# Will this change to a Trainium2 kernel pass its check?

The kernel runs 3 model parts in a row (retnet, hunyuan, clip) on the 8 cores of one Trainium2 chip. It is written with Tile and Bass and kept as a source tree under src/, which a build step joins into one file. The check builds it, runs it in the instruction-level simulator with the race detector on, and compares the outputs with a reference. The source before the change passes.

## The change

~~~diff
--- a/src/hunyuan/ffn.py
+++ b/src/hunyuan/ffn.py
@@ -5,6 +5,7 @@
 from src.common.norm import centred, feature_sum, rsqrt_ln
 from src.common.order import scoped
 from src.hunyuan.config import D, HALF, HT, KT, NT, OWN, RUN, SL
+FIRST_PIECE = 3
 HALVES = 2
 @scoped
 def centre(L):
@@ -76,12 +77,14 @@
     dst = L.hid[:, ht, 3 * hf:3 * hf + 3, :].rearrange("p i (r j) -> p r i j", r=8)
     nc.scalar.activation(dst, u[:].rearrange("p r (i j) -> p r i j", j=16), ACT.Gelu_apprx_tanh, bias=L.bup[:, ht:ht + 1])
 @scoped
-def up_first(L, meanwhile):
+def up_first(L, between, meanwhile):
     ups = [L.bank("up", [128, 8, HALF]) for _ in range(HT)]
     for kt in range(KT):
         for ht in range(HT):
             product(L.nc, ups[ht][:], [up_pair(L, 0, ht, kt)], opens=kt == 0, closes=kt == KT - 1)
-    meanwhile()
+        if kt == FIRST_PIECE - 1:
+            between(L)
+    meanwhile(L)
     for ht in range(HT):
         up_finish(L, ups[ht], 0, ht)
 @scoped
--- a/src/hunyuan/layer.py
+++ b/src/hunyuan/layer.py
@@ -10,7 +10,7 @@
     text_bias, text_copy, text_norm, text_scale, text_share, text_turn, turn_mix2,
 )
 from src.hunyuan.ffn import (
-    COLUMNS, HALVES, alloc_ffn, centre, deviation, down_columns, down_finish, down_matmul, gate_rows, hand_rows, own_gate,
+    COLUMNS, FIRST_PIECE, HALVES, alloc_ffn, centre, deviation, down_columns, down_finish, down_matmul, gate_rows, hand_rows, own_gate,
     move_gate, parts_sent, prepare_up, residual_rows, send_part, split_gate, up_first, up_second,
 )
 from src.hunyuan.loads import load_attention, load_cross, load_down, load_ffn
@@ -87,7 +87,7 @@
     load_ffn(L)
 def second_norm(L, open_next):
     centre(L)
-    for i, (k0, k1) in enumerate(((0, 3), (3, KT))):
+    for i, (k0, k1) in enumerate(((0, FIRST_PIECE), (FIRST_PIECE, KT))):
         L.block.broadcast(L.cAll[0][:, :, k0:k1, :], L.cT[:, 0, k0:k1, :], f"c{i}", repeat="R p m t -> S p R m t")
     deviation(L)
     L.block.broadcast(L.rall[:], L.rstd[:], "rall", repeat="R p t -> S p R t")
@@ -99,12 +99,13 @@
     alloc_ffn(L)
     L.warm_pe(6, 4)
     prepare_up(L)
+    up_first(L, gate, residual_rows)
+def gate(L):
     finish_mod(L, 5)
     split_gate(L)
     for g in (0, 4, 8):
         gate_rows(L, g)
     own_gate(L)
-    up_first(L, lambda: residual_rows(L))
 def open_last(L, landing, slots):
     L.recv = [L.tile("recv", [128, 8, SL], BF) for _ in range(NT)]
     L.block = L.exchange.open([*L.recv, *landing], numbered(part=NT, sent=HALVES) + slots, reads=NT, stream="last")
--- a/src/hunyuan/plan.py
+++ b/src/hunyuan/plan.py
@@ -8,7 +8,7 @@
 """
 ORDER_OUTPUT = "km0 km1 gain share f2 base w73 mix0 w71 mix1 o0 o1 o2 load"
 ORDER_CROSS = """
-cq0 bco cq1 cn0 mod3 cq2 cn1 cs0 cq3 cn2 cs1 cT0 cs2 w22 cv0 cn3 cT1 f3 cs3 w32 cv1 cT2 w22 mT0 cv2 cT3
-co0 cv3 mT1 co1 mT2 mod5 co2
+cq0 bco cq1 cn0 mod3 cq2 cn1 cs0 cq3 cn2 cs1 cT0 cs2 w22 cv0 cn3 cT1 cs3 w32 cv1 cT2 w22 mT0 cv2 cT3
+co0 cv3 mT1 co1 mT2 f3 w41 co2 mod5
 """
 
~~~

## Review

The diff moves the gate work of mod 5 inside up_first and reorders ORDER_CROSS. This look asks how src/hunyuan/layer.py turns the tokens f3, w41 and mod5 into steps.

~~~text
$ cat -n src/hunyuan/layer.py | sed -n '1,80p'
1	from src.common.exchange import numbered
2	from src.common.handover import own_rows
3	from src.common.names import ACT, BF
4	from src.common.order import known_at_end, run_words
5	from src.common.planner import Cost, act, mm
6	from src.hunyuan.attn import alloc_attention, alloc_mix, exp_scores, first_max, max_row, score_max, share_mix, weigh_values
7	from src.hunyuan.config import D, E, H, HALF, HT, KT, M_TXT, NT, OWN, RUN, SL
8	from src.hunyuan.cross import (
9	    add_b_co, alloc_cross, co_part, cq_group, cq_norm, cross_scores, cross_turn, cross_values, text_gain, text_kv,
10	    text_bias, text_copy, text_norm, text_scale, text_share, text_turn, turn_mix2,
11	)
12	from src.hunyuan.ffn import (
13	    COLUMNS, HALVES, alloc_ffn, centre, deviation, down_columns, down_finish, down_matmul, gate_rows, hand_rows, own_gate,
14	    move_gate, parts_sent, prepare_up, residual_rows, send_part, split_gate, up_first, up_second,
15	)
16	from src.hunyuan.loads import load_attention, load_cross, load_down, load_ffn
17	from src.hunyuan.mod import LATE, finish_mod, part_mod2, share_late, share_mod2
18	from src.hunyuan.oproj import o_group, residual_base, turn_mix
19	from src.hunyuan.plan import ORDER_ATTENTION, ORDER_CROSS, ORDER_HEADS, ORDER_OUTPUT
20	from src.hunyuan.qkv import (
21	    alloc_qkv_phase, ln_apply, ln_stats, qk_bias, qk_norm, qk_rms, qk_turn, qkv_matmul, turn_tiles, v_bias, v_matmul,
22	)
23	from src.hunyuan.vectors import setup_constants, turn_head_vectors, turn_vectors
24	STEPS = {
25	    "t": turn_tiles, "s": ln_stats, "a": ln_apply, "q": qkv_matmul, "v": v_matmul, "z": qk_bias, "b": v_bias, "n": qk_rms,
26	    "m": qk_norm, "k": qk_turn, "h": turn_head_vectors,
27	    "own": lambda L: own_tokens(L), "part": lambda L, _: part_mod2(L), "mod": lambda L, i: share_mod2(L) if i == 2 else share_late(L, i), "e": first_max,
28	    "E": exp_scores, "V": weigh_values, "M": score_max, "R": max_row, "X": share_mix,
29	    "w": lambda L, bank, n: L.warm_pe(bank, n), "memT": text_turn, "memC": text_copy,
30	    "kv": text_kv, "kz": text_bias, "kn": text_norm, "km": text_scale, "vec": turn_vectors, "f": finish_mod, "base": residual_base, "mix": turn_mix,
31	    "gain": text_gain, "share": text_share,
32	    "o": lambda L, i: o_group(L, 4 * i),
33	    "cq": cq_group, "bco": add_b_co, "cn": cq_norm, "cs": cross_scores, "cT": cross_turn, "cv": cross_values,
34	    "load": load_cross, "sg": split_gate, "mT": turn_mix2, "co": co_part,
35	}
36	def early_exchanges(L):
37	    L.m2 = L.tile("m2", [128, 8, KT])
38	    return [L.m2], ["m2", "m2_read"]
39	def open_first(L):
40	    L.late = {i: L.tile(f"late{i}", [128, 8, n * KT]) for i, n in LATE.items()}
41	    L.Kall = L.tile("Kall", [128, 8, 2, M_TXT], BF)
42	    L.Vall = L.tile("Vall", [128, 8, 2, 2, E + 1], BF)
43	    L.mixg = [L.tile(f"mixg{hf}", [HALF, 8, SL], BF) for hf in range(2)]
44	    L.own = L.tile("own", [OWN, D], BF)
45	    landing = [*L.late.values(), L.Kall, L.Vall, *L.mixg, L.own]
46	    L.block = L.first = L.exchange.open(landing, ["m3", "m5", "own", "k", "v", "mix0", "mix1"], reads=1, stream="ffn")
47	def own_tokens(L):
48	    own_rows(L.block, L.own[:], L.x, "own", RUN)
49	    L.block.release("own")
50	def prepare(L):
51	    alloc_qkv_phase(L)
52	    setup_constants(L)
53	def heads(L, more):
54	    alloc_attention(L)
55	    run_words(L, ORDER_HEADS, STEPS | more)
56	def attention(L):
57	    nc = L.nc
58	    L.kc = L.tile("kc", [128, 2, M_TXT], BF)
59	    L.vc = L.tile("vc", [128, 2, 2, E + 1], BF)
60	    nc.gpsimd.memset(L.vc[:, :, :, E:E + 1], 1.0)
61	    nc.gpsimd.memset(L.kc[64:128, :, :], 0.0)
62	    L.xpT = L.tile("xpT", [128, KT, OWN])
63	    L.x1T = L.tile("x1T", [128, KT, OWN])
64	    L.x1b = L.tile("x1b", [128, KT, OWN], BF)
65	    L.mixT = L.tile("mixT", [128, KT, OWN], BF)
66	    alloc_mix(L)
67	    load_attention(L)
68	    with nc.named_scope("self_attention"):
69	        run_words(L, ORDER_ATTENTION, STEPS)
70	def output(L):
71	    L.nc.scalar.preload_act_table_set("natural_log_exp_and_others")
72	    run_words(L, ORDER_OUTPUT, STEPS)
73	def open_second(L):
74	    L.rstd = L.tile("rstd", [128, OWN])
75	    L.qc = L.tile("qc", [E, H, OWN], BF)
76	    L.cT = L.tile("cT", [128, 2, KT, HALF], BF)
77	    L.x2rows = L.tile("x2rows", [OWN, D], BF)
78	    L.rall = L.tile("rall", [128, 8, OWN])
79	    L.x2tok = L.tile("x2tok", [128, NT, SL], BF)
80	    L.cAll = [L.tile("cAll", [128, 8, KT, HALF], BF) for _ in range(2)]
~~~

This look asks what each function of src/hunyuan/ffn.py, which the diff changes, reads, writes and allocates.

~~~text
$ cat -n src/hunyuan/ffn.py | sed -n '1,80p'
1	import concourse.bass as bass
2	from src.common.handover import rows_to_dies
3	from src.common.matmul import accumulate, add_up, product, split, turn
4	from src.common.names import ACT, ALU, AX, BF, each
5	from src.common.norm import centred, feature_sum, rsqrt_ln
6	from src.common.order import scoped
7	from src.hunyuan.config import D, HALF, HT, KT, NT, OWN, RUN, SL
8	HALVES = 2
9	@scoped
10	def centre(L):
11	    nc = L.nc
12	    mean = L.bank("mean", [128, OWN])
13	    feature_sum(nc, mean[:], L.ones[:], [L.x2b[:, m, :] for m in range(KT)])
14	    for hf in range(2):
15	        ts = slice(HALF * hf, HALF * hf + HALF)
16	        centred(nc, L.cT[:, hf, :, :], mean[:, ts], L.x2T[:, :, ts], D)
17	@scoped
18	def deviation(L):
19	    nc = L.nc
20	    nc.vector.tensor_tensor(L.csq[:], L.cT[:], L.cT[:], ALU.mult)
21	    var = L.bank("var", [128, OWN])
22	    feature_sum(nc, var[:], L.ones[:], [L.csq[:, :, m, :] for m in range(KT)])
23	    rsqrt_ln(nc, L.rstd[:], var[:], 1.0 / D, L.eps)
24	def alloc_ffn(L):
25	    L.part = {}
26	    L.hid = L.tile("hid", [128, HT, NT, 128], BF)
27	    L.o = [area.tile("o", [128, SL], BF) for area in (L.areas["o_a"], L.areas["o_b"]) for _ in range(NT // 2)]
28	@scoped
29	def prepare_up(L):
30	    nc = L.nc
31	    s3, L.bup = L.tile("s3", [128, KT, 2], BF), L.tile("bup", [128, HT])
32	    split(nc, s3, L.modT[:, KT:2 * KT])
33	    bps = L.bank("bup", [128, HT, 2])
34	    for kt in range(KT):
35	        cols = [L.wup.row(kt)[:, 128 * ht:128 * ht + 128] for ht in range(HT)]
36	        accumulate(nc, [(bps[:, ht, :], w, s3[:, kt, :], ht == kt == 0, kt == KT - 1) for ht, w in enumerate(cols)])
37	        nc.vector.tensor_scalar(L.wup.row(kt), L.wup.row(kt), L.modT[:, 2 * KT + kt:2 * KT + kt + 1], None, ALU.mult)
38	    nc.vector.tensor_reduce(L.bup[:], bps[:], AX.X, ALU.add)
39	    nc.vector.tensor_tensor(L.bup[:], L.bup[:], L.vecT[:, L.vcol["b_up"]:L.vcol["b_up"] + HT], ALU.add)
40	def split_gate(L):
41	    L.gate = L.tile("gate", [128, D])
42	    L.m5 = L.tile("m5", [128, KT, 2], BF)
43	    split(L.nc, L.m5, L.modT[:, 3 * KT:4 * KT])
44	@scoped
45	def gate_rows(L, g):
46	    nc = L.nc
47	    n = min(4, KT - g)
48	    ps = L.bank("gate", [128, 4, 128])
49	    for i in range(n):
50	        product(nc, ps[:, i, :], [(L.m5[:, g + i, j:j + 1].to_broadcast([128, 128]), L.ident[:]) for j in range(2)])
51	    nc.scalar.copy(L.gate[:, 128 * g:128 * (g + n)], ps[:, 0:n, :].rearrange("p a b -> p (a b)"))
52	@scoped
53	def own_gate(L):
54	    pid = L.program.rank(L.nc.scalar)
55	    L.gsl = L.tile("gsl", [128, SL])
56	    L.nc.scalar.copy(L.gsl[:], L.gate[:, bass.ds(pid * SL, SL)])
57	@scoped
58	def residual_rows(L):
59	    nc = L.nc
60	    gb = L.tile("gb5", [128, KT])
61	    b0 = L.vcol["b_down"]
62	    nc.vector.tensor_tensor(gb[:], L.modT[:, 3 * KT:4 * KT], L.vecT[:, b0:b0 + KT], ALU.mult)
63	    xb = L.tile("xb", [128, KT, OWN], BF)
64	    nc.vector.tensor_tensor(xb[:], L.x2T[:], each(gb[:], OWN), ALU.add)
65	    for m0, m1 in ((0, 6), (6, KT)):
66	        tp = L.bank("x2", [128, 8, 128], BF)
67	        turn(nc, tp, [xb[:, m, :] for m in range(m0, m1)], L.ident)
68	        nc.scalar.copy(L.x2rows[:, 128 * m0:128 * m1], tp[0:OWN, 0:m1 - m0, :].rearrange("p a b -> p (a b)"))
69	    L.second.broadcast(L.x2tok[:], L.x2rows[:], "x2", rearrange="R (t j) (S n) -> S (R j) t n", sizes={"j": 16, "n": SL})
70	def up_pair(L, hf, ht, kt):
71	    return L.wup.row(kt)[:, 128 * ht:128 * ht + 128], L.cAll[hf][:, :, kt, :]
72	def up_finish(L, up, hf, ht):
73	    nc = L.nc
74	    u = L.scratch("u3", [128, 8, HALF])
75	    nc.vector.tensor_tensor(u[:], up[:], L.rall[:, :, HALF * hf:HALF * hf + HALF], ALU.mult)
76	    dst = L.hid[:, ht, 3 * hf:3 * hf + 3, :].rearrange("p i (r j) -> p r i j", r=8)
77	    nc.scalar.activation(dst, u[:].rearrange("p r (i j) -> p r i j", j=16), ACT.Gelu_apprx_tanh, bias=L.bup[:, ht:ht + 1])
78	@scoped
79	def up_first(L, meanwhile):
80	    ups = [L.bank("up", [128, 8, HALF]) for _ in range(HT)]
~~~

The ffn.py lines show up_first taking HT banks named up at line 80, gate_rows taking banks named gate at line 48 and residual_rows banks named x2 at line 66. Open hazards: banks shared between up and gate, and the moved f3 and mod5. The layer.py lines map the token f to finish_mod and mod to share_late for any number but 2, both from src/hunyuan/mod.py. This look asks what finish_mod and share_late read and write.

~~~text
$ cat -n src/hunyuan/mod.py | sed -n '1,80p'
1	from src.common.matmul import accumulate, product, split
2	from src.common.names import ACT, ALU, AX, BF
3	from src.common.order import scoped
4	from src.hunyuan.config import D, KT, SL
5	COLS = [slice(128 * j, 128 * j + 128) for j in range(KT)]
6	@scoped
7	def silu_cond(L):
8	    nc = L.nc
9	    c = L.bank("cond", [128, 2])
10	    product(nc, c[:, 0:1], [(L.cond[0:1, 0:128], L.ones[0:1, 0:1])])
11	    product(nc, c[0:48, 1:2], [(L.cond[0:1, 128:SL], L.ones[0:1, 0:1])])
12	    t = L.tile("silt", [128, 2])
13	    L.sil = L.tile("sil", [128, 2, 2], BF)
14	    nc.vector.memset(t[:], 0.0)
15	    nc.scalar.activation(t[:, 0:1], c[:, 0:1], ACT.Tanh, scale=0.5)
16	    nc.scalar.activation(t[0:48, 1:2], c[0:48, 1:2], ACT.Tanh, scale=0.5)
17	    nc.vector.tensor_scalar(t[:], t[:], 0.5, 0.5, ALU.mult, ALU.add)
18	    nc.vector.tensor_tensor(t[:, 0:1], t[:, 0:1], c[:, 0:1], ALU.mult)
19	    nc.vector.tensor_tensor(t[0:48, 1:2], t[0:48, 1:2], c[0:48, 1:2], ALU.mult)
20	    split(nc, L.sil, t[:])
21	def natural_log(L):
22	    L.nc.scalar.preload_act_table_set("natural_log_exp_and_others")
23	def mod_matmuls(L, pieces, cols, part, at_once=None):
24	    nc, n = L.nc, len(cols)
25	    ps = L.bank("mod", [128, len(pieces) * n, 2])
26	    for k, rows in ((0, 128), (1, 48)):
27	        slots = [(ps[:, i * n + j, :], w[k][:, c], L.sil[0:rows, k, :], i + j + k == 0, k == 1)
28	                 for i, w in enumerate(pieces) for j, c in enumerate(cols)]
29	        step = at_once if at_once and k == 0 else len(slots)
30	        for at in range(0, len(slots), step):
31	            accumulate(nc, slots[at:at + step])
32	            if step < len(slots):
33	                yield
34	    nc.vector.tensor_reduce(part, ps[:], AX.X, ALU.add)
35	@scoped
36	def mod_matvec(L, pieces, cols, part):
37	    for _ in mod_matmuls(L, pieces, cols, part):
38	        pass
39	def mod_finish(L, every, dst, bias):
40	    nc = L.nc
41	    nc.vector.tensor_reduce(dst, every.rearrange("p r t -> p t r"), AX.X, ALU.add)
42	    nc.vector.tensor_tensor(dst, dst, bias, ALU.add)
43	def mod01_tiles(L):
44	    L.m01 = L.tile("m01", [128, 8, 2 * KT])
45	    L.part01 = L.tile("part01", [128, 2 * KT])
46	    L.mod01 = L.tile("mod01", [128, 2 * KT])
47	def matmuls_mod01(L):
48	    return mod_matmuls(L, L.wm01, [slice(t, D, KT) for t in range(KT)], L.part01[:], at_once=2)
49	def share_mod01(L, block, matmuls):
50	    for _ in matmuls:
51	        pass
52	    block.broadcast(L.m01[:], L.part01[:], "m01", repeat="R p t -> S p R t")
53	def finish_mod01(L):
54	    mod_finish(L, L.m01[:], L.mod01[:], L.b01[:].rearrange("p i t -> p (i t)"))
55	    L.nc.vector.tensor_scalar(L.mod01[:, KT:], L.mod01[:, KT:], 1.0, None, ALU.add)
56	def part_mod2(L):
57	    L.part2 = L.tile("part2", [128, KT])
58	    mod_matvec(L, L.wm2, COLS, L.part2[:])
59	def share_mod2(L):
60	    L.rows_block.broadcast(L.m2[:], L.part2[:], "m2", read="m2_read", repeat="R p t -> S p R t")
61	def mod2_sent(L):
62	    L.rows_block.wait_reads("m2_read", 1, [L.part2])
63	LATE = {3: 2, 5: 1}
64	def share_late(L, i):
65	    part = L.tile(f"part{i}", [128, LATE[i] * KT])
66	    mod_matvec(L, L.wm[i], COLS, part[:])
67	    L.first.broadcast(L.late[i][:], part[:], f"m{i}", repeat="R p t -> S p R t")
68	def finish_mod(L, i):
69	    at = slice((i - 2) * KT, (i - 2 + LATE.get(i, 1)) * KT)
70	    mod_finish(L, L.m2[:] if i == 2 else L.late[i][:], L.modT[:, at], L.vecT[:, at])
~~~

The mod.py lines 25, 36 to 41 and 64 to 70 show share_late(5) taking a bank mod, a tile part5 and a broadcast on L.first under m5, with finish_mod(5) reducing late5 into modT. Which area does src/hunyuan/config.py give the tiles, and where are the bank names mapped?

~~~text
$ cat -n src/hunyuan/config.py | sed -n '1,80p'
1	from src.common.arena import Banks
2	from src.common.matmul import warm
3	from src.common.names import EVERY, F32
4	from src.common.program import Stages
5	T, D, H, E = 768, 1408, 16, 88
6	KT = D // 128
7	NT = T // 128
8	M_TXT, D_TXT = 256, 1024
9	HID = 6144 // 8
10	HT = HID // 128
11	SL = D // 8
12	OWN = T // 8
13	HALF = OWN // 2
14	RUN = 16
15	SCALE = 0.106600358
16	EPS = 1e-6
17	def input_shard_spec():
18	    cols, rows, vec = (None, EVERY), (EVERY, None), (EVERY,)
19	    return {
20	        "cond": cols, "w_mod": rows,
21	        "w_q": cols, "w_k": cols, "w_v": cols, "b_q": vec, "b_k": vec, "b_v": vec,
22	        "w_ck": cols, "w_cv": cols, "b_ck": vec, "b_cv": vec,
23	        "w_up": cols, "b_up": vec, "w_down": rows,
24	    }
25	AREA_OF = {
26	    "cond": "early", "b01": "early", "bqkv": "early", "sil": "early", "part01": "early",
27	    "hrows": "early", "m01": "m01", "mod01": "m01", "m2": "m2", "own": "own", "memx": "memx", "memT": "memT", "w_ck": "w_ck", "w_cv": "w_cv",
28	    "vrows": "vectors", "bckv": "vectors",
29	    "Kall": "kept_a", "Vall": "kept_a", "mixg": "kept_a", "kc": "kept_a", "vc": "kept_a", "x1T": "kept_a",
30	    "x1b": "kept_a", "mixT": "kept_a", "qT": "heads", "kT": "heads", "V": "heads", "hT": "hT",
31	    "qc": "second1", "cT": "second1", "x2rows": "second2", "rall": "second2", "x2tok": "x2tok", "cAll": "gathered",
32	    "mix2": "cross", "x2b": "cross", "csq": "cross", "gate": "gate", "hid": "hid", "xb": "xb", "recv": "recv",
33	    "part_a": "part", "part_b": "part_b", "part_c": "part_c", "gsl2": "gsl2",
34	    "": "kept_b",
35	}
36	ROTATING = {
37	    "xh": ("xn", 4), "pt": ("pt", 3), "mix": ("mix", 2), "u": ("kept_a", 2), "p": ("cross", 2), "cpt": ("cross", 2),
38	    "q2": ("cross", 2), "u3": ("u3", 3), "t4": ("t4", 1),
39	    **{name: ("kept_b", 2) for name in ("sq", "rec", "cneg", "crec")}, "lnst": ("kept_b", 3), "z": ("kept_b", 3),
40	    **{name: ("kept_b", 4) for name in ("ss", "zn", "neg", "negb")},
41	}
42	PLACED = "w_o_a w_o_b w_mod01 w_mod2 w_mod345 w_qkv w_cq w_co_a w_co_b w_up w_down o_a o_b"
43	class Layer(Stages):
44	    def __init__(self, program, ins, out):
45	        super().__init__(program, "hunyuan", ins, out, AREA_OF, ROTATING, PLACED.split())
46	        self.bank = Banks(self.arena, "hunyuan")
47	    def warm_pe(self, bank, n):
48	        warm(self.nc, self.arena.bank("warm", [128, 512], F32, bank)[:], self.wide[:, 0:128], self.wide[:], n)
~~~

The config.py lines 26 to 35 place gate in area gate, xb in xb, cT in second1, and m5, s3, bup, gsl and gb5 in kept_b; bank numbers are not there, and line 46 makes L.bank a Banks of src/common/arena.py. How do Arena, Banks, Ring and Area place tiles and banks?

~~~text
$ cat -n src/common/arena.py | sed -n '1,80p'
1	from src.common.memory import AREAS, BANKS, END
2	from src.common.names import F32
3	BANK = 2048
4	def size_of(shape, dtype):
5	    size = 4 if dtype == F32 else 2
6	    for n in shape[1:]:
7	        size *= n
8	    return -(-size // 32) * 32
9	class Arena:
10	    def __init__(self, tc, stack):
11	        self.sbuf = stack.enter_context(tc.sbuf_pool(name="arena", bufs=1))
12	        self.psum = stack.enter_context(tc.psum_pool(name="banks", bufs=1))
13	        self.serial = 0
14	    def at(self, name, shape, dtype, offset):
15	        assert offset + size_of(shape, dtype) <= END, name
16	        self.serial += 1
17	        return self.sbuf.tile(shape, dtype, name=f"{name}_{self.serial}", offset=offset)
18	    def bank(self, name, shape, dtype, b):
19	        self.serial += 1
20	        return self.psum.tile(shape, dtype, name=f"{name}_{self.serial}", offset=BANK * b)
21	class Banks:
22	    def __init__(self, arena, layer):
23	        self.arena, self.plan = arena, BANKS[layer]
24	        self.taken = dict.fromkeys(self.plan, 0)
25	    def __call__(self, name, shape, dtype=F32):
26	        k, self.taken[name] = self.taken[name], self.taken[name] + 1
27	        return self.arena.bank(name, shape, dtype, int(self.plan[name][k % len(self.plan[name])]))
28	class GivenBanks(Banks):
29	    given = ()
30	    def __call__(self, name, shape, dtype=F32):
31	        b, *self.given = self.given
32	        assert str(b) in self.plan[name], name
33	        return self.arena.bank(name, shape, dtype, b)
34	class Ring:
35	    def __init__(self, arena, name, first, size, n, shape, dtype):
36	        self.arena, self.name, self.first, self.size, self.n = arena, name, first, size, n
37	        self.shape, self.dtype, self.turn = shape, dtype, 0
38	    def next(self, shape=None, dtype=None):
39	        shape, dtype = shape or self.shape, dtype or self.dtype
40	        assert size_of(shape, dtype) <= self.size, self.name
41	        k, self.turn = self.turn, (self.turn + 1) % self.n
42	        return self.arena.at(self.name, shape, dtype, self.first + k * self.size)
43	class Area:
44	    def __init__(self, arena, name):
45	        self.arena, self.name = arena, name
46	        self.start, self.size = AREAS[name]
47	        self.used, self.rings = 0, {}
48	    def take(self, name, size, at=None):
49	        if at is None:
50	            at, self.used = self.used, self.used + size
51	        assert at + size <= self.size, (self.name, name, at, size, self.size)
52	        return self.start + at
53	    def tile(self, name, shape, dtype, at=None):
54	        return self.arena.at(name, shape, dtype, self.take(name, size_of(shape, dtype), at))
55	    def ring(self, name, shape, dtype, n, at=None, room=None):
56	        size = room or size_of(shape, dtype)
57	        return Ring(self.arena, name, self.take(name, n * size, at), size, n, shape, dtype)
58	    def turn(self, name, shape, dtype, n=2, room=None):
59	        if name not in self.rings:
60	            self.rings[name] = self.ring(name, shape, dtype, n, room=room)
61	        return self.rings[name].next(shape, dtype)
~~~

arena.py lines 21 to 27 rotate the bank digits of BANKS by calls per name, so the order of calls for different names does not change the numbers. Lines 1 and 23 take AREAS and BANKS from src/common/memory.py. Which banks do up, gate, x2, mod, bup and co hold?

~~~text
$ cat -n src/common/memory.py | sed -n '62,115p'
62	        fixed h.hT h.own h.heads h.w_ck h.memx h.m2 h.m01 h.xn h.x h.w_qkv h.memT h.early h.w_mod2 h.w_cv h.kept_a h.kept_b h.vectors""",
63	    "hunyuan attention": """
64	        fixed h.w_o_a h.own h.heads h.w_ck h.memx h.m2 h.m01 h.w_o_b h.pt h.mix h.w_mod345 h.memT h.w_cv h.kept_a h.kept_b h.vectors""",
65	    "hunyuan cross": "fixed h.w_o_a h.w_cq h.w_co_a h.w_co_b h.w_mod345 h.cross h.second1 h.second2 h.x2tok h.kept_a h.kept_b h.vectors h.gathered",
66	    "hunyuan up": """
67	        fixed h.w_up h.gathered h.part h.w_down h.gate h.hid h.recv h.t4 h.xb h.u3 h.second2 h.x2tok h.kept_b h.vectors
68	        h.o_a c.xn_a
69	        c.tokens_a c.w_qkv c.masks c.rows c.tokens_bc c.cols c.other c.w_o_first""",
70	    "hunyuan down": """
71	        fixed h.part_c h.gsl2 h.o_a h.o_b h.part h.w_down h.part_b h.hid h.recv h.t4 h.x2tok h.kept_b h.vectors
72	        c.h0 c.hid c.x c.mix c.own c.temp c.smask c.probs c.pt c.xn_a
73	        c.tokens_a c.w_qkv c.masks c.rows c.tokens_bc c.cols c.other c.w_o_first""",
74	    "clip start": """
75	        fixed h.o_a h.o_b c.xn c.tokens_a c.h0 c.hid c.x c.hm c.mix c.own c.cols c.other c.w_o_first c.w_qkv c.masks c.rows
76	        c.tokens_bc c.yall c.ha""",
77	    "clip": """
78	        fixed h.o_a h.o_b c.late c.ln c.h0 c.hid c.x c.hm c.mix c.own c.cols c.w_up c.w_down c.other c.smask c.pt c.probs
79	        c.y c.recv c.temp c.w_qkv c.masks c.rows c.w_o c.yall c.ha""",
80	}
81	def check(stage, names):
82	    full = {"r": "retnet", "h": "hunyuan", "c": "clip"}
83	    spans = [(*AREAS[".".join(full.get(part, part) for part in name.split("."))], name) for name in names.split()]
84	    spans.sort()
85	    for (at, size, name), (start, _, other) in zip(spans, [*spans[1:], (END, 0, "the end")]):
86	        assert at % 32 == 0 and at + size <= start, (stage, name, other)
87	for item in STAGES.items():
88	    check(*item)
89	BANKS = {
90	    "retnet": {
91	        "v_ps": "076000", "g_ps": "543226", "qk_ps": "212613", "st_ps": "27175724", "mix_ps": "045341", "mixT_ps": "534660",
92	        "o_ps": "175767", "x1_ps": "532323", "u_ps": "454545", "hidT_ps": "111113", "d_ps": "0270" + 4 * "0267" + "6734",
93	        "sum_ps": "7",
94	    },
95	    "hunyuan": {
96	        "cond": "4", "mod": "6055", "heads": "7", "tp": "012", "qk": "34", "vv": "56", "tq": "7", "first_max": "013501351701",
97	        "s": "017010101017017017", "st": "24", "pv": "6", "memT": "62", "kT": "6", "vectors": "0",
98	        "own": "12", "mixT": "3", "acc": "012", "cq": "01", "css": "2", "cs": "34730147", "ctp": "5", "cpv": "6", "m2T": "2",
99	        "co": "017", "mean": "3", "gate": "56", "var": "4", "bup": "7", "up": "012345", "x2": "67", "dn": "012345",
100	    },
101	    "clip": {"t": "120", "mm": "345", "s": "67"},
102	}
~~~

memory.py line 99 gives up the banks 0 to 5 and gate the banks 5 and 6, so gate_rows(0) and gate_rows(8) take bank 5 while ups[5] stands partly accumulated in it. Which docs lines say when a tile placed at an offset may be written?

~~~text
$ grep -rnE 'pool\.tile\(|tile\(.*offset|TileReleased|tile_release|implicit(ly)? release|last (use|access).*tile|older tile|slot wait' docs
(library or docs, not printed)
~~~

The docs result pointed to docs/trainium-docs/programming-models/02-tile.md line 48, the section on tile offsets. What does the section say of an older tile that is still used after a newer one on the same bytes was written?

~~~text
$ cat -n docs/trainium-docs/programming-models/02-tile.md | sed -n '14,76p'
(library or docs, not printed)
~~~

The 02-tile.md lines 46 to 64 say that the first write of a tile waits for the last use of earlier written tiles on its bytes. Does src/ keep program order on each engine or let the scheduler reorder?

~~~text
$ grep -rnE 'manual_schedule|high_priority|TileContext|schedule=|priority|in_order|reorder' src
src/schedule.py:18:    with program.tc.manual_schedule():
src/common/planner.py:47:    def __init__(self, name, gen, priority):
src/common/planner.py:48:        self.name, self.gen, self.priority = name, gen, priority
src/common/planner.py:71:def run(k, gens, priority, block):
src/common/planner.py:88:                tuned = priority.get(s.name, ())
src/common/planner.py:90:                options.append((at, rank, s.priority, s))
~~~

The grep in src/ points to src/schedule.py line 18 as the one manual_schedule. This look asks whether the docs say that the scheduler keeps program order on each engine or moves matmuls past blocked ones.

~~~text
$ grep -rnE 'manual_schedule|program order|priority|reorder|Deadlock|issue order' docs/trainium-docs/programming-models/02-tile.md
(library or docs, not printed)
~~~

02-tile.md lines 184 to 206 say that inside a manual_schedule region the listed engines, or all engines where none are listed, issue in written order, and that the compile ends in a deadlock report where an instruction waits for a pool slot whose release comes only from an instruction written later on its own engine. Does the region of schedule.py contain second_norm?

~~~text
$ cat -n src/schedule.py | sed -n '1,80p'
1	from src.clip import layer as clip
2	from src.clip import loads as clip_loads
3	from src.hunyuan import layer as hunyuan
4	from src.hunyuan import loads as hunyuan_loads
5	from src.retnet import layer as retnet
6	from src.common.handover import LeftOver
7	from src.common.names import rows
8	from src.common.order import known_at_end
9	from src.clip.config import CHUNKS, Layer as Clip
10	from src.clip.start import first_norm_rows
11	from src.clip.vectors import spread_first_vectors
12	from src.hunyuan.config import Layer as Hunyuan
13	from src.hunyuan.mod import finish_mod01, matmuls_mod01, mod01_tiles, mod2_sent, natural_log, share_mod01, silu_cond
14	from src.hunyuan.qkv import alloc_heads, ln_apply, ln_stats
15	from src.retnet.ffn import parts_sent, rows_sent, store_rows
16	from src.retnet.plan import FFN_FIRST, FFN_LAST, FFN_SECOND, FFN_THIRD
17	def run(program, ins, outs):
18	    with program.tc.manual_schedule():
19	        program.consts.make()
20	        r = retnet.start(program, ins["retnet"], outs[0])
21	        retnet.attention(r)
22	        h = Hunyuan(program, ins["hunyuan"], outs[1])
23	        hunyuan_loads.prefetch(h, r.x1r[1])
24	        retnet.last_mix(r)
25	        retnet_to_hunyuan(r, h)
26	        hunyuan.attention(h)
27	        hunyuan.output(h)
28	        hunyuan.cross(h)
29	        c = Clip(program, ins["clip"], outs[2])
30	        hunyuan_to_clip(h, c)
31	        program.exchange.close()
32	def retnet_to_hunyuan(r, h):
33	    mod01_tiles(h)
34	    retnet.open_ffn(r, [h.m01], ["m01"])
35	    retnet.feed_forward(r, FFN_FIRST)
36	    hunyuan_loads.prefetch_qkv(h, [r.x1r[b] for b in (2, 3, 3)])
37	    for i, order in enumerate(FFN_SECOND):
38	        retnet.feed_forward(r, order)
39	        if i == 0:
40	            silu_cond(h)
41	    retnet.open_rows(r, *hunyuan.early_exchanges(h))
42	    h.rows_block = r.rows_block
43	    alloc_heads(h)
44	    r.beside = matmuls_mod01(h)
45	    retnet.feed_forward(r, "X5 D0")
46	    share_mod01(h, r.ffn_block, r.beside)
47	    hunyuan_loads.prefetch_text(h, r.x1r[5])
48	    r.beside = ()
49	    retnet.feed_forward(r, FFN_THIRD)
50	    hunyuan.prepare(h)
51	    h.x = [rows(r.rows[b][:]) for b in sorted(r.rows)]
52	    finish_mod01(h)
53	    h.neghalf = r.neghalf
54	    for tt, (up, down) in enumerate(FFN_LAST):
55	        retnet.feed_forward(r, up)
56	        ln_stats(h, tt)
57	        ln_apply(h, tt)
58	        retnet.feed_forward(r, down)
59	    natural_log(h)
60	    for b in (0, 1, 2):
61	        store_rows(r, b)
62	    def last_product(_):
63	        retnet.feed_forward(r, "D5")
64	    def last_rows(_, b):
65	        retnet.feed_forward(r, f"Y{b}")
66	    def last_stores(_):
67	        hunyuan_loads.load_mod2(h, r.recv[5])
68	        for b in (3, 4, 5):
69	            store_rows(r, b)
70	    def open_first(_):
71	        parts_sent(r)
72	        rows_sent(r)
73	        mod2_sent(h)
74	        hunyuan.open_first(h)
75	    hunyuan.heads(h, {"D": last_product, "Y": last_rows, "stores": last_stores, "open": open_first})
76	def hunyuan_to_clip(h, c):
77	    left = LeftOver(h.program, h.out)
78	    tokens = clip.token_tiles(c, hunyuan.D)
79	    def open_last():
80	        landing, slots = clip.early_exchanges(c)
~~~

The bank table of memory.py lines 95 to 100 gives gate 5, 6, 5 and ups[5] bank 5 if no earlier call of the same name has moved its rotation. This look asks where those names are drawn and where second_norm, up_first and gate_rows are called in src/.

~~~text
$ grep -rnE 'second_norm|up_first|gate_rows|up_second|bank\("(gate|up|x2|var|bup|mean|dn)"' src
src/hunyuan/layer.py:13:    COLUMNS, HALVES, alloc_ffn, centre, deviation, down_columns, down_finish, down_matmul, gate_rows, hand_rows, own_gate,
src/hunyuan/layer.py:14:    move_gate, parts_sent, prepare_up, residual_rows, send_part, split_gate, up_first, up_second,
src/hunyuan/layer.py:88:def second_norm(L, open_next):
src/hunyuan/layer.py:105:        gate_rows(L, g)
src/hunyuan/layer.py:107:    up_first(L, lambda: residual_rows(L))
src/hunyuan/layer.py:120:        up_second(L, ht)
src/hunyuan/ffn.py:12:    mean = L.bank("mean", [128, OWN])
src/hunyuan/ffn.py:21:    var = L.bank("var", [128, OWN])
src/hunyuan/ffn.py:33:    bps = L.bank("bup", [128, HT, 2])
src/hunyuan/ffn.py:45:def gate_rows(L, g):
src/hunyuan/ffn.py:48:    ps = L.bank("gate", [128, 4, 128])
src/hunyuan/ffn.py:66:        tp = L.bank("x2", [128, 8, 128], BF)
src/hunyuan/ffn.py:79:def up_first(L, meanwhile):
src/hunyuan/ffn.py:80:    ups = [L.bank("up", [128, 8, HALF]) for _ in range(HT)]
src/hunyuan/ffn.py:88:def up_second(L, ht):
src/hunyuan/ffn.py:89:    up = L.bank("up", [128, 8, HALF])
src/hunyuan/ffn.py:105:        down_columns(L, tt, columns, L.bank("dn", [128, 512]))
src/schedule.py:84:    hunyuan.second_norm(h, open_last)
~~~

schedule.py line 18 opens manual_schedule without an engine list around everything, and line 84 calls second_norm inside hunyuan_to_clip, called at line 30 in that region. The grep over src/ shows gate drawn at ffn.py line 48 and up at lines 80 and 89.

## Verdict

1. The change calls gate (finish_mod(5), split_gate, gate_rows, own_gate) inside up_first after kt == 2, with KT = 1408 // 128 = 11; eight passes over kt remain. Before, the gate work ended before up_first (the diff; layer.py lines 105 and 107).
2. HT = 768 // 128 = 6 (config.py lines 9 and 10). memory.py line 99 gives up "012345" and gate "56"; arena.py lines 25 to 27 rotate per name. ups[5] gets bank 5, and the three gate calls get 5, 6, 5.
3. Before, the gate tiles were copied out by ffn.py line 51 before ups[5] took bank 5. Now the matmuls of kt 0 to 2 have written ups[5] when gate_rows(0) writes bank 5. 02-tile.md line 48 makes that write wait for the last use of ups[5], in up_finish.
4. up_finish needs the matmul of kt 10. schedule.py line 18 fixes the written order on every engine, so on PE that matmul stands behind the gate_rows matmul (ffn.py line 50). Each waits on the other; the build likely reports a deadlock (02-tile.md line 206).
5. Weighed lower: f3 still writes modT before prepare_up reads it (mod.py line 70, ffn.py lines 32 and 37). The load and exchange waits around mod5, and w41 on bank 4, were not followed to the end and stay open.

Forecast: deadlock.

## The check

~~~text
tile_stack_retnet_hunyuan_clip_b.py: 50 modules, 3135 lines
E   concourse.bass_interp.DeadlockException: Deadlock detected!
E   Tile gate_686_4616 (needed by I-4617, InstMatmult from src/common/matmul.py:6) is waiting for a slot of tag 'offset=10240 bytes=2048 bufs=1 align_bytes=32' of pool 'banks' (bufs=1); all of that tag's slots are held by up_683_4590.
E   If the tiles on a line above must be live at the same time, raise bufs= for their tag or give some of them another tag.
E   If tiles on the same bytes must be live at the same time, give one of them other bytes, for example with offset= or a larger ring window.
Core 0 deadlocked waiting for tile slot gate_686_4616 (space=PSUM, bytes=262144, tag=Some("offset=10240 bytes=2048 bufs=1 align_bytes=32_banks_98")) in I-4617
(cores stuck: [0]; every core's waits and its program are in check.log)
1 failed
~~~

## Finding the cause

The build confirms it: the gate tile for I-4617 waits for bank offset 10240, held by up_683, 10240 being 5 times 2048, the BANK of arena.py line 3. Which instructions does check.log name as waiting?

~~~text
$ grep -rnE 'waiting|Deadlock|held by|I-46[0-9][0-9]|stuck|blocked' check.log
3:Core 0, ins I-4618, InstMatmult from src/common/matmul.py:6 deadlocked waiting for instruction I-4617, InstMatmult from src/common/matmul.py:6 to start in instruction I-4618
4:Core 0, ins I-4619, InstMatmult from src/common/matmul.py:6 deadlocked waiting for instruction I-4618, InstMatmult from src/common/matmul.py:6 to start in instruction I-4619
5:Core 0, ins I-4620, InstMatmult from src/common/matmul.py:6 deadlocked waiting for instruction I-4618, InstMatmult from src/common/matmul.py:6 to start in instruction I-4620
6:Core 0, ins I-4620, InstMatmult from src/common/matmul.py:6 deadlocked waiting for instruction I-4619, InstMatmult from src/common/matmul.py:6 to start in instruction I-4620
7:Core 0, ins I-4621, InstMatmult from src/common/matmul.py:6 deadlocked waiting for instruction I-4618, InstMatmult from src/common/matmul.py:6 to start in instruction I-4621
8:Core 0, ins I-4621, InstMatmult from src/common/matmul.py:6 deadlocked waiting for instruction I-4620, InstMatmult from src/common/matmul.py:6 to start in instruction I-4621
9:Core 0, ins I-4622, InstMatmult from src/common/matmul.py:6 deadlocked waiting for instruction I-4618, InstMatmult from src/common/matmul.py:6 to start in instruction I-4622
10:Core 0, ins I-4622, InstMatmult from src/common/matmul.py:6 deadlocked waiting for instruction I-4620, InstMatmult from src/common/matmul.py:6 to start in instruction I-4622
11:Core 0, ins I-4622, InstMatmult from src/common/matmul.py:6 deadlocked waiting for instruction I-4621, InstMatmult from src/common/matmul.py:6 to start in instruction I-4622
12:Core 0, ins I-4623, InstMatmult from src/common/matmul.py:6 deadlocked waiting for instruction I-4618, InstMatmult from src/common/matmul.py:6 to start in instruction I-4623
13:Core 0, ins I-4623, InstMatmult from src/common/matmul.py:6 deadlocked waiting for instruction I-4620, InstMatmult from src/common/matmul.py:6 to start in instruction I-4623
14:Core 0, ins I-4623, InstMatmult from src/common/matmul.py:6 deadlocked waiting for instruction I-4622, InstMatmult from src/common/matmul.py:6 to start in instruction I-4623
15:Core 0, ins I-4624, InstMatmult from src/common/matmul.py:6 deadlocked waiting for instruction I-4618, InstMatmult from src/common/matmul.py:6 to start in instruction I-4624
16:Core 0, ins I-4624, InstMatmult from src/common/matmul.py:6 deadlocked waiting for instruction I-4620, InstMatmult from src/common/matmul.py:6 to start in instruction I-4624
17:Core 0, ins I-4624, InstMatmult from src/common/matmul.py:6 deadlocked waiting for instruction I-4622, InstMatmult from src/common/matmul.py:6 to start in instruction I-4624
18:Core 0, ins I-4624, InstMatmult from src/common/matmul.py:6 deadlocked waiting for instruction I-4623, InstMatmult from src/common/matmul.py:6 to start in instruction I-4624
[cut]
~~~

A cure would draw gate from banks outside 0 to 5, where x2 has 6 and 7, bup has 7 and warm_pe has 6. This look asks which calls, those of Clip included, stand around second_norm.

~~~text
$ grep -rnE 'bank|second_norm|first_norm|up_|hunyuan\.down|spread_first|clip\.|clip_loads' src/schedule.py
2:from src.clip import loads as clip_loads
9:from src.clip.config import CHUNKS, Layer as Clip
10:from src.clip.start import first_norm_rows
11:from src.clip.vectors import spread_first_vectors
78:    tokens = clip.token_tiles(c, hunyuan.D)
80:        landing, slots = clip.early_exchanges(c)
84:    hunyuan.second_norm(h, open_last)
86:    clip_loads.prefetch(c)
89:        clip.prepare(c)
90:        spread_first_vectors(c)
91:        for _ in first_norm_rows(c, CHUNKS[0]):
93:    hunyuan.down(h, tokens, first_chunk)
94:    products = hunyuan.last_products(h, c.bank)
95:    sums = hunyuan.last_sums(h, tokens, {3: ("rows", "b"), 4: ("rows", "c")}, 7.0, c.bank)
96:    clip.both_layers(c, {("rows", "a"): 2.0}, products, sums, left)
~~~

The build confirms the bank cycle; what mod5 after co2 does to the m5 broadcast was left open in the review. Which loads, queues and gates does src/common/stream.py keep, and on what does later(behind=...) depend?

~~~text
$ cat -n src/common/stream.py | sed -n '1,70p'
1	from contextlib import contextmanager
2	from dataclasses import dataclass, field
3	from src.common.order import after, seen_by
4	@dataclass
5	class Load:
6	    key: str
7	    moves: list
8	    tiles: list = field(default_factory=list)
9	    lane: str = "bulk"
10	    after: str = ""
11	@dataclass
12	class Gate:
13	    sem: object
14	class Stream:
15	    RING = 30
16	    def __init__(self, tc):
17	        self.tc, self.nc = tc, tc.nc
18	        self.queues = {"bulk": tc.nc.sync, "early": tc.nc.scalar, "own": tc.nc.gpsimd}
19	        self.ring = [tc.alloc_semaphore(f"stream{i}") for i in range(self.RING)]
20	        self.gates = 0
21	        self.sems = {}
22	        self.flight = []
23	    def gate(self):
24	        self.gates += 1
25	        return self.tc.alloc_semaphore(f"gate{self.gates}")
26	    def take(self, keys):
27	        assert len(keys) <= self.RING, keys
28	        taken = dict(zip(keys, self.ring))
29	        self.ring = self.ring[len(keys):] + self.ring[:len(keys)]
30	        return taken
31	    @contextmanager
32	    def section(self, name, plan, done=None):
33	        loads = [x for x in plan if isinstance(x, Load)]
34	        counts = {}
35	        for x in loads:
36	            counts[x.key] = counts.get(x.key, 0) + 16 * len(x.moves)
37	        own = dict.fromkeys(x.key for x in loads if x.lane == "own")
38	        self.sems = self.take([key for key in counts if key not in own])
39	        done = {} if done is None else done
40	        for key, sem in self.sems.items():
41	            done[sem, counts[key]] = [t for x in loads if x.key == key for t in x.tiles]
42	        self.sems |= {key: self.tc.alloc_semaphore(f"own_{key}") for key in own}
43	        with self.nc.named_scope("load_" + name), self.tc.tile_critical(name="load_" + name, done=done):
44	            for item in plan:
45	                if isinstance(item, Gate):
46	                    self.nc.sync.wait_ge(item.sem, 1)
47	                    continue
48	                queue = self.queues[item.lane]
49	                if item.after:
50	                    queue.wait_ge(self.sems[item.after], counts[item.after])
51	                for out, src in item.moves:
52	                    queue.dma_start(out=out, in_=src).then_inc(self.sems[item.key], 16)
53	            yield self.sems
54	    def load(self, name, plan, seen=None):
55	        if seen is not None:
56	            seen_by(self.nc.sync, [seen])
57	        with self.section(name, plan):
58	            pass
59	    def hold(self, engine, key):
60	        with self.tc.tile_critical(name=f"hold_{key}", done={}):
61	            engine.wait_ge(self.sems[key], 16)
62	    def later(self, plan, seen=None, behind=None):
63	        if seen is not None:
64	            seen_by(self.nc.sync, [seen])
65	        for item in plan:
66	            for out, src in item.moves:
67	                dma = self.queues[item.lane].dma_start(out=out, in_=src)
68	                if behind is not None:
69	                    after(self.tc, dma, behind, "loads go between the exchanges")
70	    def paced(self, out, src, depth, due=None):
~~~

This look asks where lib/concourse/tile.py defines wait_inc.

~~~text
$ grep -rnE 'def wait_inc|def remote_dma_broadcast_einops|block_collective|def collective' lib/concourse/tile.py
(library or docs, not printed)
~~~

The printed check.log lines 3 to 18 show matmuls from I-4618 to I-4624 waiting for earlier ones, back to I-4617; stream.py line 69 ties the loads of later to behind where it is given; tile.py line 727 defines wait_inc. Which Clip calls stand between second_norm and down, where banks 6 and 7 could be drawn?

~~~text
$ cat -n src/schedule.py | sed -n '76,100p'
76	def hunyuan_to_clip(h, c):
77	    left = LeftOver(h.program, h.out)
78	    tokens = clip.token_tiles(c, hunyuan.D)
79	    def open_last():
80	        landing, slots = clip.early_exchanges(c)
81	        landing += [*c.tokens.values(), left.rows]
82	        hunyuan.open_last(h, landing, [f"rows{t}" for t in tokens] + slots + [left.slot])
83	        c.first_block = h.block
84	    hunyuan.second_norm(h, open_last)
85	    left.mine = [o[:] for o in h.o]
86	    clip_loads.prefetch(c)
87	    known_at_end(h.nc, [h.rall, h.x2tok, h.cAll[1]])
88	    def first_chunk():
89	        clip.prepare(c)
90	        spread_first_vectors(c)
91	        for _ in first_norm_rows(c, CHUNKS[0]):
92	            pass
93	    hunyuan.down(h, tokens, first_chunk)
94	    products = hunyuan.last_products(h, c.bank)
95	    sums = hunyuan.last_sums(h, tokens, {3: ("rows", "b"), 4: ("rows", "c")}, 7.0, c.bank)
96	    clip.both_layers(c, {("rows", "a"): 2.0}, products, sums, left)
~~~

This look asks which instructions the docstring of wait_inc lists as waiting.

~~~text
$ cat -n lib/concourse/tile.py | sed -n '727,806p'
(library or docs, not printed)
~~~

schedule.py lines 84 to 93 show first_chunk passed to down, which is called after second_norm, so the Clip work in it is written later. Does the build place all gate tiles once they take banks 6 and 7?

The message names gate_686, needed by the matmul I-4617, waiting for offset 10240 (5 times BANK 2048 of src/common/arena.py line 3) in pool banks, held by up_683. memory.py line 99 gives gate "56" and up "012345", so ups[5] and the first gate tile share bank 5. The changed up_first calls between(L), which is gate, after kt == FIRST_PIECE - 1: bank 5 then holds a sum of three of eleven products. The gate matmul waits for the last use of ups[5] in up_finish, which needs the product of kt 10, and manual_schedule (schedule.py line 18) keeps that product behind the gate matmul on PE. The new call between(L) set it off, with the gate row of BANKS left as it was. Banks 6 and 7 are outside the row of up.

~~~diff
--- a/src/common/memory.py
+++ b/src/common/memory.py
@@ -96,7 +96,7 @@
         "cond": "4", "mod": "6055", "heads": "7", "tp": "012", "qk": "34", "vv": "56", "tq": "7", "first_max": "013501351701",
         "s": "017010101017017017", "st": "24", "pv": "6", "memT": "62", "kT": "6", "vectors": "0",
         "own": "12", "mixT": "3", "acc": "012", "cq": "01", "css": "2", "cs": "34730147", "ctp": "5", "cpv": "6", "m2T": "2",
-        "co": "017", "mean": "3", "gate": "56", "var": "4", "bup": "7", "up": "012345", "x2": "67", "dn": "012345",
+        "co": "017", "mean": "3", "gate": "67", "var": "4", "bup": "7", "up": "012345", "x2": "67", "dn": "012345",
     },
     "clip": {"t": "120", "mm": "345", "s": "67"},
 }
~~~

The check likely passes. The gate tiles take banks 6, 7 and 6; the warm matmuls on 6 and the bup reduction on 7 are written before them, and each x2 tile waits for an ACT copy of a gate tile that is written before it, so no wait on a bank points to later work on the same engine.

~~~text
tile_stack_retnet_hunyuan_clip_b.py: 50 modules, 3135 lines
Relative error of output 0 in the simulator: 4.580e-03
Relative error of output 1 in the simulator: 5.366e-03
Relative error of output 2 in the simulator: 6.734e-03
1 passed
~~~

## Why

In src/hunyuan/ffn.py the changed up_first calls gate after three of the eleven kt steps, while ups[5] holds a partial sum. BANKS in src/common/memory.py gave up "012345" and gate "56", so the first gate tile fell on bank 5, which ups[5] held. Its matmul waited for the last use of ups[5], in up_finish; the remaining products of ups[5] were written behind that matmul on PE, inside the manual_schedule region of src/schedule.py. Tile's scheduler reported the deadlock at the build: gate_686 waited for offset 10240, held by up_683. With only the gate row changed to "67", the check passed, the reordered ORDER_CROSS included. In these runs, gate tiles on banks 5 and 6 held when written ahead of the up_first call and failed inside its accumulation, where banks 6 and 7 held.

Read before the verdict: src/hunyuan/layer.py:1-80, src/hunyuan/ffn.py:1-80, src/hunyuan/mod.py:1-80, src/hunyuan/config.py:1-80, src/common/arena.py:1-80, src/common/memory.py:62-115, docs/trainium-docs/programming-models/02-tile.md:14-76, src/schedule.py:1-80.
